# Will this change to a Trainium2 kernel pass its check?

The kernel runs 3 model parts in a row (bitnet, griffin, tinyllama) on the 8 cores of one Trainium2 chip. It is written with Tile and Bass and kept as a source tree under src/, which a build step joins into one file. The check builds it, runs it in the instruction-level simulator with the race detector on, and compares the outputs with a reference. The source before the change passes.

## The change

~~~diff
--- a/src/bitnet/inputs.py
+++ b/src/bitnet/inputs.py
@@ -23,6 +23,8 @@
 def turn(k):
     nc, a = k.nc, k.arena
     x, ident = a["b_xtok"], a["c_ident"]
+    nc.gpsimd.memset(a["b_ss"][:], 1.0)
+    squares(k, (0, 1, 2))
     for i0 in range(0, KC, 3):
         n = min(3, KC - i0)
         ps = a.bank("tp", (128, 3, TOKENS), BF16)
@@ -33,16 +35,15 @@
                 )
         for i in range(n):
             dst, g = a["b_xT"][:, i0 + i, :], k.rows.col("b_ga", i0 + i)
-            if i == 1 and i0 > 6:
+            if (i0 + i) % 2:
                 nc.scalar.activation(dst, ps[:, i, :], ACT.Copy, scale=g)
             else:
                 nc.vector.tensor_scalar_mul(dst, ps[:, i, :], g)
-def squares(k):
+def squares(k, tiles):
     nc, a = k.nc, k.arena
-    ss = a["b_ss"]
-    nc.gpsimd.memset(ss[:], 1.0)
-    for t, (_, n) in enumerate(TILES):
-        nc.scalar.activation(a["b_junk"][:n], a["b_xtok"][:n, t, :], ACT.Square, accum_out=ss[:n, t : t + 1])
+    for t in tiles:
+        n = TILES[t][1]
+        nc.scalar.activation(a["b_junk"][:n], a["b_xtok"][:n, t, :], ACT.Square, accum_out=a["b_ss"][:n, t : t + 1])
 def scale(k):
     spread(k, k.arena["b_rb"][:], rstd(k, k.arena["b_ss"][:], D, EPS), TILES)
 def residual(k):
--- a/src/bitnet/mlp.py
+++ b/src/bitnet/mlp.py
@@ -52,7 +52,8 @@
         for m in range(4):
             banks.append(Sums(k, 1 if m == 3 else 2, n))
             k.marks[f"b_gate{c}"] = feed(m, order[:HALF])
-        r3 = scales(k, c, sums)
+            if m == 1:
+                r3 = scales(k, c, sums)
         feed(0, order[HALF:])
         spread(k, a[f"b_r3{c}"][:], r3, [(0, own), (own, own)])
     def group(m):
--- a/src/bitnet/plan.py
+++ b/src/bitnet/plan.py
@@ -34,8 +34,8 @@
         Buf("b_xrr", (128, OWNS), BF16, B_QKV, B_WO),
         Buf("b_wgu", (128, KC, 2, FFC), BF16, B_QKV, B_MLP),
         Buf("b_wgur", (128, KC, 2, 64), BF16, B_WO, B_MLP),
-        Buf("b_wd", (128, 3, D), BF16, B_MLP, B_DOWN),
-        Buf("b_wdr", (128, D), BF16, B_MLP, B_DOWN),
+        Buf("b_wd", (128, 3, D), BF16, B_WO, B_DOWN),
+        Buf("b_wdr", (128, D), BF16, B_WO, B_DOWN),
         Buf("b_gated", (128, 2, 2, CHUNKS[0][1]), F32, B_MLP, B_MLP),
     ]
     for c, (_, n) in enumerate(CHUNKS):
--- a/src/bitnet/proj.py
+++ b/src/bitnet/proj.py
@@ -27,7 +27,8 @@
     feed = lambda j, heads: sums[j].feed(0, [(outs[j][1](i), moving(k, c, landed, i, outs[j][2])) for i in heads])
     for heads in ARRIVALS[:2]:
         for j in range(3):
-            feed(j, heads)
+            last = feed(j, heads)
+    k.marks.setdefault("b_proj", last)
     for m in range(2):
         feed(m, ARRIVALS[2])
         nc.vector.tensor_add(x1[:, m, :], sums[m].ps[:], a["b_xr"][:, m, t0 : t0 + n])
--- a/src/bitnet/rotary.py
+++ b/src/bitnet/rotary.py
@@ -1,6 +1,7 @@
 from concourse import bass
 from src.bitnet.config import CHUNKS, OWN, SCALE, TILES, TOKENS
 from src.common.cores import BF16
+from src.common.mm import chain
 def tables(k):
     nc, a = k.nc, k.arena
     cs = a["b_cs"]
@@ -31,6 +32,7 @@
     t1, t2 = (a["b_turn"][:, k.turns % 2, i, :n] for i in range(2))
     nc.vector.tensor_mul(t1, ps, a["b_cosT"][:, row, :n])
     nc.vector.tensor_mul(t2, ps, a["b_sinT"][:, row, :n])
-    nc.vector.tensor_add(dst[0:64, :], t1[0:64, :], t2[64:128, :])
-    nc.vector.tensor_add(dst[64:128, :], t1[64:128, :], t2[0:64, :])
+    out = a.bank("acc", (128, n))
+    chain(nc, out[:], [(a["c_ident"][:], t1), (a["c_swap"][:], t2)])
+    nc.scalar.copy(dst, out[:])
 
--- a/src/common/consts.py
+++ b/src/common/consts.py
@@ -7,6 +7,7 @@
     return [
         Buf("c_ident", (128, 128), BF16, *ALWAYS),
         Buf("c_ones", (128, 128), BF16, *ALWAYS),
+        Buf("c_swap", (128, 128), BF16, *ALWAYS),
         Buf("c_ones8", (8, 1), F32, *ALWAYS),
         Buf("c_half", (8, 2), F32, *ALWAYS),
     ]
@@ -17,6 +18,8 @@
     nc.gpsimd.affine_select(
         ident[:], ones[:], pattern=[[-1, 128]], compare_op=ALU.is_equal, fill=0.0, base=0, channel_multiplier=1
     )
+    for h in range(2):
+        nc.gpsimd.tensor_copy(a["c_swap"][:, 64 * h : 64 * h + 64], ident[:, 64 - 64 * h : 128 - 64 * h])
     nc.vector.memset(a["c_ones8"][:], 1.0)
     for h in range(2):
         nc.vector.tensor_reduce(out=a["c_half"][:, h : h + 1], in_=ident[:8, h:8:2], op=ALU.add, axis=k.X)
--- a/src/griffin/gates.py
+++ b/src/griffin/gates.py
@@ -28,7 +28,6 @@
         for j, (name, bias) in enumerate((("g_tr", 2), ("g_ti", 4))):
             b = h[:, bias + m : bias + m + 1]
             nc.scalar.activation(a[name][:, m, :], banks[m][j], ACT.Tanh, bias=b, scale=0.5)
-    for m in range(2):
         s, keep = h[:, m : m + 1], a["g_tr"][:, m, :]
         nc.scalar.activation(keep, keep, ACT.Exp, bias=s, scale=s)
     for m in range(2):
--- a/src/griffin/inputs.py
+++ b/src/griffin/inputs.py
@@ -16,7 +16,8 @@
         for m in range(2):
             banks[j, m] = Sums(k, 1, TOKENS)
             feed(j, m, ORDER[:HALF])
-    scale = Rstd(k, rows, D, EPS)
+        if j == 0:
+            scale = Rstd(k, rows, D, EPS)
     feed(0, 0, ORDER[HALF:])
     scale.spread(rs[:])
     nc.gpsimd.memset(a["g_u"][:, :, : TAPS - 1], 0.0)
--- a/src/griffin/mlp.py
+++ b/src/griffin/mlp.py
@@ -20,7 +20,8 @@
         return last
     for m in range(GROUPS):
         feed(m, ORDER[:HALF])
-    scale = Rstd(k, rows, D, EPS)
+        if m == 1:
+            scale = Rstd(k, rows, D, EPS)
     for m in range(GROUPS):
         k.marks[f"g_gate{m}"] = feed(m, ORDER[HALF:])
         if m == 0:
--- a/src/schedule.py
+++ b/src/schedule.py
@@ -51,7 +51,6 @@
             tinyllama_in = griffin(k, griffin_in)
             tinyllama(k, *tinyllama_in)
 def bitnet_attention(k):
-    b_inputs.squares(k)
     k.rows.turn(k, first=True)
     b_inputs.turn(k)
     b_att.masks(k)
@@ -79,6 +78,9 @@
     for c in range(2):
         b_proj.project(k, c, mixes)
         x1.append(b_proj.hand_out(k, c))
+        if c == 0:
+            k.stream.hold(k.marks["b_proj"])
+            b_mlp.load_down(k)
     g_gates.constants(k)
     k.arena.enter(stages.B_MLP)
     for c in range(2):
@@ -97,7 +99,7 @@
     return x
 def load_griffin(k):
     k.stream.hold(k.marks["b_gate0"])
-    for load in (b_mlp.load_down, g_in.load, g_gates.load, g_proj.load, g_mlp.load):
+    for load in (g_in.load, g_gates.load, g_proj.load, g_mlp.load):
         load(k)
 def griffin(k, x):
     u = g_in.branches(k, *x)
~~~

## Review

The diff moves b_wd and b_wdr in src/bitnet/plan.py from stage B_MLP to B_WO. This look reads the whole plan: which tiles are live in B_WO, and how are lifetimes declared?

~~~text
$ cat -n src/bitnet/plan.py | sed -n '1,70p'
1	from concourse import bass
2	from src.bitnet.config import CHUNKS, D, DH, FFC, KC, MAIN, MIX, OWN, OWNS, TOKENS
3	from src.common.arena import Buf
4	from src.common.cores import BF16, F32
5	from src.common.stages import B_ATT, B_DOWN, B_MLP, B_QKV, B_WO, G_GATE, G_IN, G_WO
6	def buffers():
7	    out = [
8	        Buf("b_xtok", (128, 3, D), BF16, B_QKV, B_QKV),
9	        Buf("b_junk", (128, D), BF16, B_QKV, B_QKV),
10	        Buf("b_xT", (128, KC, TOKENS), BF16, B_QKV, B_QKV),
11	        Buf("b_ss", (128, 3), F32, B_QKV, B_QKV),
12	        Buf("b_rb", (128, TOKENS), F32, B_QKV, B_QKV),
13	        Buf("b_cs", (128, 3, 4, 64), BF16, B_QKV, B_QKV),
14	        Buf("b_cosT", (128, 3, TOKENS), F32, B_QKV, B_QKV),
15	        Buf("b_sinT", (128, 3, TOKENS), F32, B_QKV, B_QKV),
16	        Buf("b_turn", (128, 2, 2, TOKENS), BF16, B_QKV, B_QKV),
17	        Buf("b_wkv", (128, KC, 2, DH), BF16, B_QKV, B_QKV),
18	        Buf("b_wq", (128, KC, 3 * DH), BF16, B_QKV, B_QKV),
19	        Buf("b_vT", (128, TOKENS), BF16, B_QKV, B_QKV),
20	        Buf("b_kT", (128, 2, TOKENS), BF16, B_QKV, B_WO),
21	        Buf("b_v", (128, 2, 3 * DH), BF16, B_QKV, B_WO),
22	        Buf("b_qT", (128, 2, TOKENS), BF16, B_QKV, B_ATT),
23	        Buf("b_qsT", (128, OWNS), BF16, B_QKV, B_ATT),
24	        Buf("b_mask", (128, 128 + TOKENS), BF16, B_QKV, B_ATT),
25	        Buf("b_p", (128, 4, TOKENS), BF16, B_ATT, B_ATT),
26	        Buf("b_pT", (128, 3, 3, 128), BF16, B_ATT, B_ATT),
27	        Buf("b_sm", (128, 3, 8), F32, B_ATT, B_ATT),
28	        Buf("b_mix", (128, MIX), BF16, B_ATT, B_MLP),
29	        Buf("b_wom", (128, KC, MAIN), BF16, B_QKV, B_WO),
30	        Buf("b_wor", (128, KC, 128), BF16, B_QKV, B_WO),
31	        Buf("b_xrtok", (128, 3, MAIN), BF16, B_QKV, B_WO),
32	        Buf("b_xrrtok", (128, 2, 128), BF16, B_QKV, B_WO),
33	        Buf("b_xr", (128, 2, TOKENS), BF16, B_QKV, B_WO),
34	        Buf("b_xrr", (128, OWNS), BF16, B_QKV, B_WO),
35	        Buf("b_wgu", (128, KC, 2, FFC), BF16, B_QKV, B_MLP),
36	        Buf("b_wgur", (128, KC, 2, 64), BF16, B_WO, B_MLP),
37	        Buf("b_wd", (128, 3, D), BF16, B_MLP, B_DOWN),
38	        Buf("b_wdr", (128, D), BF16, B_MLP, B_DOWN),
39	        Buf("b_gated", (128, 2, 2, CHUNKS[0][1]), F32, B_MLP, B_MLP),
40	    ]
41	    for c, (_, n) in enumerate(CHUNKS):
42	        own, c = OWN[c], str(c)
43	        out += [
44	            Buf("b_x1" + c, (128, 2, n), F32, B_WO, G_IN),
45	            Buf("b_x1r" + c, (128, own), F32, B_WO, G_IN),
46	            Buf("b_sq" + c, (128, 2, n), BF16, B_WO, B_MLP),
47	            Buf("b_sqr" + c, (128, own), BF16, B_WO, B_MLP),
48	            Buf("b_xg0" + c, (128, n), BF16, B_WO, B_DOWN),
49	            Buf("b_xg1" + c, (128, n), BF16, B_WO, B_DOWN),
50	            Buf("b_xgr" + c, (128, own), BF16, B_WO, B_DOWN),
51	            Buf("b_st" + c, (1, n + own), F32, B_WO, B_DOWN),
52	            Buf("b_r3" + c, (128, n), F32, B_MLP, B_MLP),
53	            Buf("b_hid" + c, (128, 3, n), BF16, B_MLP, B_DOWN),
54	            Buf("b_hidr" + c, (128, n), BF16, B_WO, B_DOWN),
55	            Buf("b_part" + c, (128, 16 * n + 8 * own), BF16, B_DOWN, G_GATE),
56	            Buf("b_y" + c, (128, 2, n), BF16, G_IN, G_WO),
57	            Buf("b_yr" + c, (128, own), BF16, G_IN, G_IN),
58	            Buf("b_ytok" + c, (own, 2, MAIN), BF16, G_IN, G_WO),
59	            Buf("b_yrtok" + c, (own, 128), BF16, G_IN, G_WO),
60	        ]
61	    return out
62	def rows(r):
63	    r.add("b_ga", 128, KC, lambda k: k.ins["bitnet_g_a"].rearrange("(i q) -> i q", q=128))
64	    gm = lambda k, q: k.ins["bitnet_g_m"].rearrange("(i q) -> i q", q=q)
65	    r.add("b_gm", 256, 1, lambda k: gm(k, 256)[bass.ds(k.cores.rank, 1), :])
66	    r.add("b_gmr", 128, 1, lambda k: gm(k, 128)[bass.ds(k.cores.pair + 16, 1), :])
67	def landings(k):
68	    return [k.arena[n][:] for n in ("b_kT", "b_v")]
~~~

src/bitnet/plan.py gives stage spans: at B_WO live are b_kT, b_wom, b_wor, b_wgu, b_wgur and others, with b_turn at line 16 in BF16; banks and placement are not shown there. The diff and the plan use the arena and its stages: where are the arena class and its enter and bank methods defined, and where are the stages entered?

~~~text
$ grep -rnE 'class |\.enter\(|\.bank\(|def (bank|enter|place|hold|load|chain|feed)|"(acc|tp)"|\.marks' src
src/main.py:12:BANKS = {"acc": 5, "tp": 2, "misc": 1}
src/griffin/gates.py:4:def load(k):
src/griffin/gates.py:26:                k.marks["g_gates"] = banks[m].feed(j, [(own_columns(w[:, i, j, :], m), x[i]) for i in part])
src/griffin/proj.py:5:def load(k):
src/griffin/inputs.py:5:def load(k):
src/griffin/inputs.py:13:    def feed(j, m, part):
src/griffin/mlp.py:7:def load(k):
src/griffin/mlp.py:10:def load_down(k):
src/griffin/mlp.py:17:    def feed(m, part):
src/griffin/mlp.py:25:        k.marks[f"g_gate{m}"] = feed(m, ORDER[HALF:])
src/schedule.py:70:    k.arena.enter(stages.B_ATT)
src/schedule.py:72:    k.arena.enter(stages.B_WO)
src/schedule.py:83:    k.arena.enter(stages.B_MLP)
src/schedule.py:86:    k.arena.enter(stages.B_DOWN)
src/schedule.py:91:    k.arena.enter(stages.G_IN)
src/schedule.py:98:def load_griffin(k):
src/schedule.py:99:    k.stream.hold(k.marks["b_gate0"])
src/schedule.py:104:    k.arena.enter(stages.G_GATE)
src/schedule.py:106:    k.stream.hold(k.marks["g_gates"])
src/schedule.py:109:    k.arena.enter(stages.G_WO)
src/schedule.py:112:    k.arena.enter(stages.G_MLP)
src/schedule.py:114:    k.stream.hold(k.marks["g_gate0"])
src/schedule.py:117:    k.arena.enter(stages.G_DOWN)
src/schedule.py:122:    k.arena.enter(stages.T_QKV)
src/schedule.py:129:    k.arena.enter(stages.T_ATT)
src/schedule.py:135:    k.arena.enter(stages.T_WO)
src/common/sums.py:18:    k.marks["added"] = sums.feed(0, [(ident, landed[:, r * n : (r + 1) * n]) for r in range(8)])
src/common/mm.py:5:def chain(nc, out, terms):
src/common/mm.py:15:class Sums:
src/common/mm.py:19:        self.ps = k.arena.bank("acc", (128, groups * n))
src/common/mm.py:20:    def feed(self, group, terms):
src/common/landing.py:11:class Landing:
src/common/cores.py:5:class Cores:
src/common/outputs.py:3:class Outputs:
src/common/outputs.py:13:        ps = a.bank("tp", (tile, tiles, 256), BF16)
src/common/arena.py:7:class Buf:
src/common/arena.py:24:def place(bufs, limit=SBUF_BYTES):
src/common/arena.py:41:class Arena:
src/common/arena.py:48:    def enter(self, stage):
src/common/arena.py:57:    def bank(self, tag, shape, dtype=mybir.dt.float32):
(93 lines in all)
~~~

The grep put placement and the enter and bank methods in src/common/arena.py and the bank counts in src/main.py:12, where acc is 5, tp 2 and misc 1. This look reads src/common/arena.py: how is placement made, what does enter allow, and what limits the bytes?

~~~text
$ cat -n src/common/arena.py | sed -n '1,75p'
1	from dataclasses import dataclass
2	from concourse import mybir
3	SBUF_BYTES = 203 * 1024
4	ALIGN = 32
5	SIZE = {mybir.dt.bfloat16: 2, mybir.dt.float32: 4, mybir.dt.int32: 4}
6	@dataclass(frozen=True)
7	class Buf:
8	    name: str
9	    shape: tuple
10	    dtype: object
11	    first: int
12	    last: int
13	    @property
14	    def bytes(self):
15	        n = SIZE[self.dtype]
16	        for s in self.shape[1:]:
17	            n *= s
18	        return -(-n // ALIGN) * ALIGN
19	ORDERS = (
20	    lambda b: (-b.bytes, b.first, b.name),
21	    lambda b: (-b.bytes * (b.last - b.first + 1), b.name),
22	    lambda b: (-min(b.last - b.first, 8), -b.bytes, b.name),
23	)
24	def place(bufs, limit=SBUF_BYTES):
25	    plans = [_place(bufs, order) for order in ORDERS]
26	    end, offsets = min(plans, key=lambda p: p[0])
27	    assert end <= limit, f"SBUF plan: ends at {end} bytes, limit {limit}"
28	    return offsets
29	def _place(bufs, order):
30	    done, offsets = [], {}
31	    for b in sorted(bufs, key=order):
32	        taken = sorted((o, o + c.bytes) for c, o in done if c.first <= b.last and b.first <= c.last)
33	        at = 0
34	        for lo, hi in taken:
35	            if at + b.bytes <= lo:
36	                break
37	            at = max(at, hi)
38	        done.append((b, at))
39	        offsets[b.name] = at
40	    return max(o + b.bytes for b, o in done), offsets
41	class Arena:
42	    def __init__(self, sbuf, psum, bufs):
43	        self.sbuf, self.psum = sbuf, psum
44	        self.bufs = {b.name: b for b in bufs}
45	        assert len(self.bufs) == len(bufs), "two buffers share a name"
46	        self.offsets = place(bufs)
47	        self.tiles, self.stage = {}, 0
48	    def enter(self, stage):
49	        assert stage > self.stage
50	        self.stage = stage
51	    def __getitem__(self, name):
52	        b = self.bufs[name]
53	        assert b.first <= self.stage <= b.last, f"{name}: stages {b.first} to {b.last}, used in {self.stage}"
54	        if name not in self.tiles:
55	            self.tiles[name] = self.sbuf.tile(list(b.shape), b.dtype, name=name, offset=self.offsets[name])
56	        return self.tiles[name]
57	    def bank(self, tag, shape, dtype=mybir.dt.float32):
58	        return self.psum[tag].tile(list(shape), dtype, name=f"ps_{tag}", tag=tag)
~~~

The diff moves the call of b_mlp.load_down in src/schedule.py and adds a k.stream.hold before it; src/common/arena.py holds placement. This look reads src/schedule.py: in which order do the stages, loads and the squares, turn and projection calls stand?

~~~text
$ cat -n src/schedule.py | sed -n '1,80p'
1	from concourse import mybir
2	from src.bitnet import attention as b_att
3	from src.bitnet import inputs as b_inputs
4	from src.bitnet import mlp as b_mlp
5	from src.bitnet import output as b_out
6	from src.bitnet import plan as b_plan
7	from src.bitnet import proj as b_proj
8	from src.bitnet import qkv as b_qkv
9	from src.bitnet import rotary as b_rot
10	from src.bitnet.config import SHARED
11	from src.common import consts, landing, norms, stages
12	from src.common.cores import Cores
13	from src.common.exchange import Exchange
14	from src.common.rows import Rows
15	from src.common.weave import weave
16	from src.griffin import gates as g_gates
17	from src.griffin import handover as g_hand
18	from src.griffin import inputs as g_in
19	from src.griffin import mlp as g_mlp
20	from src.griffin import output as g_out
21	from src.griffin import plan as g_plan
22	from src.griffin import proj as g_proj
23	from src.tinyllama import attention as t_att
24	from src.tinyllama import cache as t_cache
25	from src.tinyllama import output as t_out
26	from src.tinyllama import plan as t_plan
27	from src.tinyllama import qkv as t_qkv
28	from src.tinyllama import rotary as t_rot
29	ENGINE = mybir.EngineType
30	ORDERED = {ENGINE.PE, ENGINE.Activation, ENGINE.DVE, ENGINE.Pool, ENGINE.SP}
31	def buffers(rows):
32	    own = consts.buffers() + rows.buffers() + landing.buffers() + norms.buffers()
33	    return own + b_plan.buffers() + g_plan.buffers() + t_plan.buffers()
34	def vectors():
35	    rows = Rows()
36	    for add in (b_plan.rows, g_plan.rows, t_plan.rows):
37	        add(rows)
38	    return rows
39	def run(k):
40	    with k.tc.manual_schedule(engines=ORDERED):
41	        k.rows.load_rows(k, first=True)
42	        b_inputs.load(k)
43	        b_inputs.load_tables(k)
44	        k.cores = Cores(k.nc)
45	        b_qkv.load(k)
46	        b_proj.load(k)
47	        consts.make(k)
48	        with Exchange(k, k.landing.aps() + b_plan.landings(k) + k.outputs.aps()) as k.exchange:
49	            mixes = bitnet_attention(k)
50	            griffin_in = bitnet_mlp(k, mixes)
51	            tinyllama_in = griffin(k, griffin_in)
52	            tinyllama(k, *tinyllama_in)
53	def bitnet_attention(k):
54	    b_inputs.squares(k)
55	    k.rows.turn(k, first=True)
56	    b_inputs.turn(k)
57	    b_att.masks(k)
58	    k.rows.load_rows(k)
59	    b_inputs.load_residual(k)
60	    kv = b_qkv.kv(k)
61	    b_inputs.scale(k)
62	    b_rot.tables(k)
63	    b_mlp.load(k)
64	    q0 = b_qkv.q(k, 0)
65	    b_qkv.trade(k, kv)
66	    b_rot.query_tables(k)
67	    b_qkv.turn_q(k, 0, q0)
68	    for head in (1, SHARED):
69	        b_qkv.turn_q(k, head, b_qkv.q(k, head))
70	    k.arena.enter(stages.B_ATT)
71	    mixes = b_att.attention(k)
72	    k.arena.enter(stages.B_WO)
73	    k.rows.turn(k)
74	    b_inputs.residual(k)
75	    return mixes
76	def bitnet_mlp(k, mixes):
77	    b_mlp.pair_up(k)
78	    x1, y = [], {}
79	    for c in range(2):
80	        b_proj.project(k, c, mixes)
~~~

Placement in src/common/arena.py:24-40 keeps apart tiles whose stages overlap, picks the plan with the least end, and limits it to the 203 * 1024 bytes of line 3; src/schedule.py:53-75 gives the order of the attention stage, and lines past 80 were not printed. The moved b_wd lives in B_DOWN too; this grep asks which lines in src/bitnet carry the projection load.

~~~text
$ grep -rnE '^[A-Z_]+(, [A-Z_]+)* = |Sums\(|\.bank\(|chain\(|rotate\(|turn|marks|^def ' src/bitnet
src/bitnet/proj.py:6:ARRIVALS = tuple([i for i in range(KC) if i % HPP in hs] for hs in ((0, 3), (1, 4), (2,)))
src/bitnet/proj.py:7:def load(k):
src/bitnet/proj.py:12:def moving(k, c, landed, i, own):
src/bitnet/proj.py:18:        return landed[2][:, cores, at : at + mine]
src/bitnet/proj.py:20:    return landed[h % 3][:, 2 * pair + h // 3, cols]
src/bitnet/proj.py:21:def project(k, c, landed):
src/bitnet/proj.py:26:    sums = [Sums(k, 1, width) for width, _, _ in outs]
src/bitnet/proj.py:38:def hand_out(k, c):
src/bitnet/proj.py:50:    return landed, share_sums(k, f"b_x1{c}", st[:])
src/bitnet/config.py:1:D = 2560
src/bitnet/config.py:2:KC = D // 128
src/bitnet/config.py:3:DH = 128
src/bitnet/config.py:4:HPP = 5
src/bitnet/config.py:5:SHARED = 2
src/bitnet/config.py:6:GROUPS = 4
src/bitnet/config.py:7:TOKENS = 320
src/bitnet/config.py:8:CHUNKS = ((0, 256), (256, 64))
src/bitnet/config.py:9:OWN = (128, 32)
src/bitnet/config.py:10:OWNS = sum(OWN)
src/bitnet/config.py:11:TILES = ((0, 128), (128, 128), (256, 64))
src/bitnet/config.py:12:MIX = 2 * TOKENS + OWNS
src/bitnet/config.py:13:MAIN = 256
src/bitnet/config.py:15:FF = 3456
src/bitnet/config.py:16:FFC = FF // 8
src/bitnet/config.py:17:SCALE = 0.088388348
src/bitnet/config.py:18:EPS = 1e-06
src/bitnet/config.py:19:TAIL = 16 * CHUNKS[0][1] + 8 * OWN[0]
src/bitnet/output.py:3:def output(k, c):
src/bitnet/output.py:6:    k.outputs.turn(tok[:], a[f"b_y{c}"][:])
src/bitnet/output.py:7:    ps = a.bank("tp", (own, 128), BF16)
src/bitnet/output.py:12:        return land[first : first + own, col : col + 128]
src/bitnet/inputs.py:7:def load(k):
src/bitnet/inputs.py:10:def load_tables(k):
src/bitnet/inputs.py:15:def load_residual(k):
src/bitnet/inputs.py:23:def turn(k):
src/bitnet/inputs.py:28:        ps = a.bank("tp", (128, 3, TOKENS), BF16)
src/bitnet/inputs.py:40:def squares(k):
src/bitnet/inputs.py:46:def scale(k):
src/bitnet/inputs.py:48:def residual(k):
src/bitnet/inputs.py:52:        ps = a.bank("tp", (128, TOKENS), BF16)
(101 lines in all)
~~~

The grep stopped at 40 lines and did not show the query, key or down-load code; it showed src/bitnet/config.py:11 with a third tile of 64 tokens, and CHUNKS at line 8. The diff adds an acc bank in rotary.py, and the count of acc banks is 5. This look at src/bitnet/qkv.py asks: how many acc tiles are live when turn_q and trade run?

~~~text
$ cat -n src/bitnet/qkv.py | sed -n '1,75p'
1	from concourse import bass
2	from src.bitnet import rotary
3	from src.bitnet.config import CHUNKS, DH, KC, OWN, OWNS, SHARED, TILES, TOKENS
4	from src.common.cores import BF16
5	from src.common.mm import chain, side_by_side
6	from src.common.layout import in_blocks
7	def load(k):
8	    a, half, pair = k.arena, k.cores.half, k.cores.pair
9	    w = {n: in_blocks(k.ins["bitnet_w_" + n]) for n in "kvq"}
10	    for i in range(0, KC, 10):
11	        for j, name in enumerate("kv"):
12	            k.stream.load(a["b_wkv"][:, i : i + 10, j, :], w[name][:, i : i + 10, bass.ds((pair + half) * DH, DH)])
13	    for i in range(0, KC, 10):
14	        k.stream.load(a["b_wq"][:, i : i + 10, :], w["q"][:, i : i + 10, bass.ds(half * 2 * DH, 3 * DH)], packet=6 * DH)
15	def kv(k):
16	    nc, a = k.nc, k.arena
17	    xT, w = a["b_xT"], a["b_wkv"]
18	    ps = [a.bank("acc", (128, TOKENS)) for _ in range(2)]
19	    side_by_side(
20	        nc, [p[:] for p in ps], [[(w[:, i, j, :], xT[:, i, :]) for j in range(2)] for i in range(KC)]
21	    )
22	    return ps
23	def trade(k, ps):
24	    nc, a = k.nc, k.arena
25	    rotary.turn(k, a["b_kT"][:, 0, :], ps[0][:], 0)
26	    nc.vector.tensor_mul(a["b_vT"][:], ps[1][:], a["b_rb"][:])
27	    v, vs = a["b_v"], a.bank("tp", (128, 3 * DH), BF16)
28	    for t, (t0, n) in enumerate(TILES):
29	        nc.tensor.transpose(vs[:n, t * DH : (t + 1) * DH], a["b_vT"][:, t0 : t0 + n], a["c_ident"][:])
30	    parts = ((128, slice(0, 2 * DH)), (TILES[2][1], slice(2 * DH, 3 * DH)))
31	    for n, cols in parts:
32	        nc.scalar.copy(v[:n, 0, cols], vs[:n, cols])
33	    k.exchange.to_sibling(
34	        (a["b_kT"][:, 1, :], a["b_kT"][:, 0, :]), *((v[:n, 1, cols], v[:n, 0, cols]) for n, cols in parts)
35	    )
36	def q(k, head):
37	    a, half = k.arena, k.cores.half
38	    xT = a["b_xT"]
39	    cols = bass.ds((1 - half) * 2 * DH, DH) if head == SHARED else bass.ds(half * DH + head * DH, DH)
40	    w = a["b_wq"][:, :, cols]
41	    ps = a.bank("acc", (128, OWNS if head == SHARED else TOKENS))
42	    if head != SHARED:
43	        chain(k.nc, ps[:], ((w[:, i, :], xT[:, i, :]) for i in range(KC)))
44	        return ps
45	    for c, ((t0, _), own) in enumerate(zip(CHUNKS, OWN)):
46	        tokens, at = bass.ds(half * own + t0, own), c * OWN[0]
47	        chain(k.nc, ps[:, at : at + own], ((w[:, i, :], xT[:, i, tokens]) for i in range(KC)))
48	    return ps
49	def turn_q(k, head, ps):
50	    a = k.arena
51	    dst = a["b_qsT"][:] if head == SHARED else a["b_qT"][:, head, :]
52	    rotary.turn(k, dst, ps[:], 2 if head == SHARED else 1)
~~~

At src/bitnet/qkv.py:18 two acc banks are live, line 41 adds one for q0, and the turn in trade adds one, which is 2 + 1 + 1 = 4 of the 5. Next, load_down moves to between the projections of chunk 0 and chunk 1, and scales moves in src/bitnet/mlp.py. Which banks does scales take beside the four sums, and which tiles does load_down write?

~~~text
$ cat -n src/bitnet/mlp.py | sed -n '1,80p'
1	from src.bitnet.config import CHUNKS, D, EPS, FFC, KC, MAIN, OWN, REM0, TAIL
2	from src.common.layout import HALF, ORDER, chunks, in_blocks, in_runs
3	from src.common.mm import ACT, Sums, chain
4	from src.common.norms import rstd, spread
5	from src.common.sums import added, partial, scatter
6	def load(k):
7	    a = k.arena
8	    for j, name in enumerate(("gate", "up")):
9	        w = k.ins["bitnet_w_" + name]
10	        k.stream.load(a["b_wgu"][:, :16, j, :], in_runs(w[:REM0, :], 16), packet=2 * FFC)
11	        k.stream.load(a["b_wgu"][:, 16:, j, :], in_blocks(w[REM0:, :]), packet=2 * FFC)
12	def load_down(k):
13	    a, w = k.arena, k.ins["bitnet_w_down"]
14	    k.nc.gpsimd.memset(a["b_wdr"][:], 0.0)
15	    for m in range(3):
16	        k.stream.load(a["b_wd"][:, m, :], w[m * 128 : (m + 1) * 128, :])
17	    k.stream.load(a["b_wdr"][16:64, :], w[384:FFC, :])
18	def pair_up(k):
19	    for j in range(2):
20	        k.nc.gpsimd.tensor_copy(k.arena["b_wgur"][:, :, j, :], k.arena["b_wgu"][:, :, j, FFC - 64 :])
21	    for c in range(2):
22	        k.nc.gpsimd.memset(k.arena[f"b_hidr{c}"][64:, :], 0.0)
23	def scales(k, c, sums):
24	    n, own, a = CHUNKS[c][1], OWN[c], k.arena
25	    ps = a.bank("misc", (own, 4))
26	    for h in range(2):
27	        terms = [(sums[:, h * own : (h + 1) * own], a["c_ones8"][:]), (sums[:, n:], a["c_half"][:, h : h + 1])]
28	        chain(k.nc, ps[:, h : h + 1], terms)
29	    return rstd(k, ps[:, :2], D, EPS, cube=True)
30	def gated(k, dst, c, turn, gate, up):
31	    nc, a = k.nc, k.arena
32	    p, n = dst.shape
33	    relu, act = (a["b_gated"][:p, turn % 2, j, :n] for j in range(2))
34	    nc.scalar.activation(relu, gate, ACT.Relu)
35	    nc.vector.tensor_mul(act, relu, up)
36	    nc.vector.tensor_mul(relu, relu, a[f"b_r3{c}"][:p])
37	    nc.vector.tensor_mul(dst, act, relu)
38	def gate_up(k, c, landed, sums):
39	    a, n, own = k.arena, CHUNKS[c][1], OWN[c]
40	    w, wr = a["b_wgu"], a["b_wgur"][:].rearrange("p i j n -> p i (j n)")
41	    rest = landed[:, 16 * n :].rearrange("p (j b t) -> p j b t", j=4, b=2)
42	    rhs = chunks(landed, n) + [rest[:, j] for j in range(4)]
43	    order = [*ORDER, *range(16, KC)]
44	    banks = []
45	    def feed(m, part):
46	        if m == 3:
47	            return banks[m].feed(0, [(wr[:, i, :], rhs[i]) for i in part])
48	        for j in range(2):
49	            last = banks[m].feed(j, [(w[:, i, j, m * 128 : (m + 1) * 128], rhs[i]) for i in part])
50	        return last
51	    def first():
52	        for m in range(4):
53	            banks.append(Sums(k, 1 if m == 3 else 2, n))
54	            k.marks[f"b_gate{c}"] = feed(m, order[:HALF])
55	        r3 = scales(k, c, sums)
56	        feed(0, order[HALF:])
57	        spread(k, a[f"b_r3{c}"][:], r3, [(0, own), (own, own)])
58	    def group(m):
59	        if m:
60	            feed(m, order[HALF:])
61	        gated(k, a[f"b_hid{c}"][:, m, :], c, m, banks[m][0], banks[m][1])
62	    def last():
63	        feed(3, order[HALF:])
64	        up = a["b_gated"][64:128, 0, 1, :n]
65	        k.nc.scalar.copy(up, banks[3].ps[64:128, :])
66	        relu, act = a["b_gated"][:64, 0, 0, :n], a["b_gated"][:64, 1, 0, :n]
67	        k.nc.scalar.activation(relu, banks[3].ps[:64, :], ACT.Relu)
68	        k.nc.vector.tensor_mul(act, relu, up)
69	        k.nc.vector.tensor_mul(relu, relu, a[f"b_r3{c}"][:64])
70	        k.nc.vector.tensor_mul(a[f"b_hidr{c}"][:64], act, relu)
71	    return [first] + [lambda m=m: group(m) for m in range(3)] + [last]
72	def down(k, c):
73	    a, n, own = k.arena, CHUNKS[c][1], OWN[c]
74	    hid, hidr, w, wr, part = a[f"b_hid{c}"], a[f"b_hidr{c}"], a["b_wd"], a["b_wdr"], a[f"b_part{c}"]
75	    def terms(cols):
76	        return [(w[:, m, cols], hid[:, m, :]) for m in range(3)] + [(wr[:, cols], hidr[:])]
77	    jobs = [(8 * n, 8, lambda g, m=m: terms(slice(g * MAIN + m, (g + 1) * MAIN, 2))) for m in range(2)]
78	    jobs.append((8 * own, 4, lambda g: terms(slice(REM0 + g * 128, REM0 + (g + 1) * 128))))
79	    landed, at = [], 0
80	    for width, groups, of in jobs:
~~~

src/bitnet/mlp.py:23-29 shows scales takes one misc bank and returns rstd of it, and load_down at lines 12-17 writes b_wd on the stream and b_wdr by a gpsimd memset and then, in rows 16 to 63, on the stream; the bank of spread was not shown. src/common/landing.py appeared in the grep, and sums come from it. How are landing tiles placed?

~~~text
$ cat -n src/common/landing.py | sed -n '1,75p'
1	from src.common.arena import Buf
2	from src.common.consts import ALWAYS
3	from src.common.cores import BF16, F32
4	SLOT = 6400
5	STATS = 384
6	SLOTS = {"b_mix": 0, "b_x1": 1, "b_sum": 2, "g_x": 0, "g_u": 1, "g_ts": 2, "g_x1": 0, "g_sum": 1, "t_x": 2, "t_mix": 0, "t_y": 1}
7	SUMS = {"b_x10": 0, "b_x11": 1, "g_x": 2, "g_x1": 0, "t_x": 2}
8	def buffers():
9	    out = [Buf(f"l_data{s}", (128, SLOT), BF16, *ALWAYS) for s in range(3)]
10	    return out + [Buf(f"l_sums{s}", (8, STATS), F32, *ALWAYS) for s in range(3)]
11	class Landing:
12	    def __init__(self, k):
13	        self.k = k
14	    def aps(self):
15	        return [self.k.arena[b.name][:] for b in buffers()]
16	    def data(self, name, width, at=0):
17	        return self.k.arena[f"l_data{SLOTS[name]}"][:, at : at + width]
18	    def sums(self, name, width):
19	        return self.k.arena[f"l_sums{SUMS[name]}"][:, :width]
~~~

src/common/landing.py:9-10 keeps the landing tiles in the ALWAYS stages, so b_wd cannot share their bytes; arrival ordering was not shown there. src/schedule.py:48 builds Exchange from src/common/exchange.py. Which counts do its sends and waits use, and could an earlier read of sums at m == 1 meet another increment?

~~~text
$ cat -n src/common/exchange.py | sed -n '1,80p'
1	from concourse import mybir
2	from concourse.libnrt import ArmIdentity, get_dma_mask_from_physical
3	from src.common.cores import CORES, GROUP
4	POOL = [mybir.EngineType.Pool]
5	SETS = 40
6	UNSETTLED = 2
7	ENGINES = 8
8	PHYSICAL = {(arm.node_id_4, arm.logical): int(arm) % 128 for arm in (ArmIdentity(i, n=512) for i in range(512))}
9	class Exchange:
10	    def __init__(self, k, landings):
11	        self.k, self.landings, self.pending = k, landings, []
12	    def __enter__(self):
13	        self.scope = self.k.tc.collective(replica_groups=GROUP, shared_outs=self.landings, sems=2 * SETS)
14	        self.cc = self.scope.__enter__()
15	        self.free = list(zip(self.cc.sems[::2], self.cc.sems[1::2]))
16	        return self
17	    def __exit__(self, *error):
18	        if error[0] is None:
19	            self._settle(0)
20	        return self.scope.__exit__(*error)
21	    def _settle(self, keep):
22	        while len(self.pending) > keep:
23	            sem, count, sources = self.pending.pop(0)
24	            self.cc.wait_inc(sem, count, acquire_for_writing=sources, block_collective=True)
25	    def _sent(self, read, count, sources):
26	        self.pending.append((read, count, sources))
27	        self._settle(UNSETTLED)
28	    def gather(self, *moves):
29	        self._broadcast(moves, "repeat")
30	    def scatter(self, *moves):
31	        self._broadcast(moves, "rearrange")
32	    def _broadcast(self, moves, kind):
33	        (sem, read), total, sources = self.free.pop(0), 0, []
34	        for dst, src, pattern, *plain in moves:
35	            total += self.cc.remote_dma_broadcast_einops(dst, src, remote_sem=sem, local_sem=read, **{kind: pattern})
36	            sources += plain or [src]
37	        self.cc.wait_inc(sem, total, acquire=[m[0] for m in moves])
38	        self._sent(read, self.k.nc.gpsimd.remote_dma_broadcast_local_sem_inc * len(moves), sources)
39	    def to_sibling(self, *moves):
40	        sem, read = self.free.pop(0)
41	        for arm in self.k.tc.SwitchCoreId(POOL, n=128):
42	            self._send(arm, arm.pa.phys ^ 1, sem, read, moves)
43	        self._sent(read, ENGINES * len(moves), [m[1] for m in moves])
44	        self.cc.wait_inc(sem, ENGINES * len(moves), acquire=[m[0] for m in moves])
45	    def to_first(self, *moves):
46	        sem, read = self.free.pop(0)
47	        for arm in self.k.tc.SwitchCoreId(POOL, n=512):
48	            rank = arm.logical % CORES
49	            first = PHYSICAL[arm.node_id_4, arm.logical - rank]
50	            self._send(arm, first, sem, read, [(dst(rank), src) for dst, src in moves])
51	            if rank == 0:
52	                total = ENGINES * len(moves) * CORES
53	                self.cc.wait_inc(sem, total, acquire=[dst(r) for dst, _ in moves for r in range(CORES)])
54	        self._sent(read, ENGINES * len(moves), [m[1] for m in moves])
55	    def _send(self, arm, target, sem, read, moves):
56	        for dst, src in moves:
57	            self.cc.remote_dma(
58	                dst,
59	                src,
60	                remote_sem=sem,
61	                local_sem=read,
62	                pid=target % CORES,
63	                routing_id=arm.pa.rid,
64	                dma_engine_mask=engines(arm.pa.phys, target),
65	            )
66	def engines(src, dst):
67	    mask = get_dma_mask_from_physical(src, dst)
68	    while mask.bit_count() > ENGINES:
69	        mask &= mask - 1
70	    return mask
~~~

src/common/exchange.py takes a fresh semaphore pair for each exchange (lines 33, 40 and 46), so moving a reader changes no count; lines 21-27 issue the wait on the local semaphore of the oldest pending exchange once more than 2 are pending. The diff also moves Rstd and scales between feeds, and src/schedule.py:11 imports norms. Which PSUM banks and tiles do Rstd, rstd and spread take, and do they reuse a scratch tile?

~~~text
$ cat -n src/common/norms.py | sed -n '1,75p'
1	from src.common.arena import Buf
2	from src.common.consts import ALWAYS
3	from src.common.cores import BF16, F32
4	from src.common.mm import ALU, chain
5	from src.common.rsqrt import rsqrt
6	TILE = 128
7	def buffers():
8	    return [
9	        Buf("n_cols", (TILE, 4, 4), F32, *ALWAYS),
10	        Buf("n_diag", (TILE, 2, 2, TILE), BF16, *ALWAYS),
11	    ]
12	def own_sums(k, row, squares):
13	    nc = k.nc
14	    ps, at = k.arena.bank("misc", (1, 512)), 0
15	    for group in squares:
16	        m = group[0].shape[-1]
17	        chain(nc, ps[:, at : at + m], [(k.arena["c_ones"][:, 0:1], sq) for sq in group])
18	        at += m
19	    nc.vector.tensor_copy(row, ps[:, :at])
20	def share_sums(k, name, row):
21	    rows = k.landing.sums(name, row.shape[-1])
22	    k.exchange.gather((rows, row, "R p n -> S (R p) n"))
23	    return rows
24	def tiles(n):
25	    count = n if n <= TILE else n // 2
26	    return [(t, count) for t in range(0, n, count)]
27	def rstd(k, sums, width, eps, cube=False):
28	    p, j = sums.shape
29	    mean, r, step = (k.arena["n_cols"][:p, i, :j] for i in range(3))
30	    k.nc.vector.tensor_scalar(mean, sums, 1.0 / width, eps, op0=ALU.mult, op1=ALU.add)
31	    rsqrt(k, r, mean, step)
32	    if cube:
33	        k.nc.vector.tensor_mul(step, r, r)
34	        k.nc.vector.tensor_mul(r, step, r)
35	    return r
36	def spread(k, out, r, spans):
37	    nc, a = k.nc, k.arena
38	    ps = a.bank("misc", (128, 512))
39	    for j, (t0, n) in enumerate(spans):
40	        hi, lo = (a["n_diag"][:n, j % 2, i, :n] for i in range(2))
41	        ident, col = a["c_ident"][:n, :n], r[:n, j : j + 1]
42	        nc.vector.tensor_scalar_mul(hi, ident, col)
43	        nc.vector.scalar_tensor_tensor(lo, ident, col, hi, op0=ALU.mult, op1=ALU.subtract)
44	        for i, part in enumerate((hi, lo)):
45	            nc.tensor.matmul(ps[:, t0 : t0 + n], lhsT=a["c_ones"][:n, :], rhs=part, start=i == 0, stop=i == 1)
46	    end = spans[-1][0] + spans[-1][1]
47	    nc.scalar.copy(out, ps[:, :end])
48	class Rstd:
49	    def __init__(self, k, rows, width, eps):
50	        self.k, self.spans = k, tiles(rows.shape[-1])
51	        ps, ones = k.arena.bank("misc", (TILE, 4)), k.arena["c_ones8"][:]
52	        for j, (t0, n) in enumerate(self.spans):
53	            k.nc.tensor.matmul(ps[:n, j : j + 1], lhsT=rows[:, t0 : t0 + n], rhs=ones, start=True, stop=True)
54	        self.r = rstd(k, ps[: self.spans[0][1], : len(self.spans)], width, eps)
55	    def spread(self, out):
56	        spread(self.k, out, self.r, self.spans)
~~~

src/common/norms.py:36-55 draws misc banks, outside the five acc banks, and r in n_cols persists until the spread with no other rstd in the moved stretches of src/bitnet/mlp.py:51-57. The wider b_wd span must still fit the byte limit. The diff takes the load of b_wd out of load_griffin, where it stood first, to an earlier place: which griffin tiles have spans that reach into the bitnet stages?

~~~text
$ cat -n src/griffin/plan.py | sed -n '1,60p'
1	from src.common.arena import Buf
2	from src.common.cores import BF16, F32
3	from src.common.stages import B_MLP, B_WO, G_DOWN, G_GATE, G_IN, G_MLP, G_WO, T_ATT, T_QKV, T_WO
4	from src.griffin.config import CHUNKS, D, FFC, KC, MAIN, TAPS, TOKENS
5	VECTORS = ("g_a", "b_y", "b_u", "rate", "b_r", "b_i", "b_o", "g_m")
6	PAIR = (128, 2, TOKENS)
7	def buffers():
8	    out = [
9	        Buf("g_wyu", (128, KC, 2, MAIN), BF16, B_MLP, G_IN),
10	        Buf("g_wri", (128, KC, 2, MAIN), BF16, B_MLP, G_GATE),
11	        Buf("g_wo", (128, KC, MAIN), BF16, B_MLP, G_WO),
12	        Buf("g_wgu", (128, KC, 2, FFC), BF16, B_MLP, G_MLP),
13	        Buf("g_wd", (128, FFC // 128, D), BF16, G_MLP, G_DOWN),
14	        Buf("g_half", (128, 8), F32, B_WO, G_GATE),
15	        Buf("g_xg0", (128, TOKENS), BF16, G_IN, G_GATE),
16	        Buf("g_xg1", (128, TOKENS), BF16, G_IN, G_GATE),
17	        Buf("g_sq", PAIR, BF16, G_IN, G_MLP),
18	        Buf("g_st", (1, TOKENS), F32, G_IN, G_GATE),
19	        Buf("g_st2", (1, TOKENS), F32, G_WO, G_DOWN),
20	        Buf("g_rs", (128, TOKENS), F32, G_IN, G_IN),
21	        Buf("g_rs2", (128, TOKENS), F32, G_MLP, G_MLP),
22	        Buf("g_tmp", (128, 2, 2, TOKENS), F32, G_IN, G_IN),
23	        Buf("g_u", (128, 2, TAPS - 1 + TOKENS), F32, G_IN, G_IN),
24	        Buf("g_side", PAIR, BF16, G_IN, G_GATE),
25	        Buf("g_uc", PAIR, F32, G_IN, G_GATE),
26	        Buf("g_ub0", (128, TOKENS), BF16, G_IN, G_WO),
27	        Buf("g_ub1", (128, TOKENS), BF16, G_IN, G_WO),
28	        Buf("g_tr", PAIR, F32, G_GATE, G_GATE),
29	        Buf("g_ti", PAIR, F32, G_GATE, G_GATE),
30	        Buf("g_root", PAIR, F32, G_GATE, G_GATE),
31	        Buf("g_trail", PAIR, F32, G_GATE, G_GATE),
32	        Buf("g_ts0", (128, TOKENS), BF16, G_GATE, G_MLP),
33	        Buf("g_ts1", (128, TOKENS), BF16, G_GATE, G_MLP),
34	        Buf("g_x1", PAIR, F32, G_WO, G_DOWN),
35	        Buf("g_x1g0", (128, TOKENS), BF16, G_WO, G_DOWN),
36	        Buf("g_x1g1", (128, TOKENS), BF16, G_WO, G_DOWN),
37	        Buf("g_gated", (128, 2, 2, TOKENS), F32, G_MLP, G_MLP),
38	        Buf("g_hid", (128, FFC // 128, TOKENS), BF16, G_MLP, G_DOWN),
39	    ]
40	    for c, (_, n) in enumerate(CHUNKS):
41	        c = str(c)
42	        out += [
43	            Buf("g_part" + c, (128, 16 * n), BF16, G_DOWN, T_ATT),
44	            Buf("g_y" + c, (128, 2, n), BF16, G_DOWN, T_WO),
45	            Buf("g_ytok" + c, (n // 2, 2, MAIN), BF16, T_QKV, T_WO),
46	        ]
47	    return out
48	def rows(r):
49	    for name in VECTORS:
50	        r.add("g_" + name, 256, 1, lambda k, name=name: k.ins["griffin_" + name].rearrange("(o n) -> o n", o=1))
51	    r.add("g_taps", 256, TAPS, lambda k: k.ins["griffin_taps"][:, :])
~~~

src/griffin/plan.py:9-14 starts four griffin weights at B_MLP and g_half at B_WO, so b_wd gains neighbours from B_WO alone; the KC, FFC and tinyllama sizes were not shown, so the exact end stays open. The rotary hunk adds matmuls with c_ident and c_swap. Which tiles, halves and row counts do t1 and t2 hold, and what fills them?

~~~text
$ cat -n src/bitnet/rotary.py | sed -n '1,40p'
1	from concourse import bass
2	from src.bitnet.config import CHUNKS, OWN, SCALE, TILES, TOKENS
3	from src.common.cores import BF16
4	def tables(k):
5	    nc, a = k.nc, k.arena
6	    cs = a["b_cs"]
7	    for q, n in ((slice(0, 2), 128), (slice(2, 3), 64)):
8	        nc.gpsimd.tensor_copy(cs[:n, q, 1, :], cs[:n, q, 0, :])
9	        nc.gpsimd.tensor_scalar_mul(cs[:n, q, 3, :], cs[:n, q, 2, :], -1.0)
10	    for i, name in enumerate(("b_cosT", "b_sinT")):
11	        ps = a.bank("tp", (128, TOKENS), BF16)
12	        for t, (t0, n) in enumerate(TILES):
13	            nc.tensor.transpose(
14	                ps[:, t0 : t0 + n],
15	                cs[:n, t, 2 * i : 2 * i + 2, :].rearrange("t h e -> t (h e)"),
16	                a["c_ident"][:n, :n],
17	            )
18	        nc.vector.tensor_mul(a[name][:, 0, :], a["b_rb"][:], ps[:])
19	def query_tables(k):
20	    a = k.arena
21	    for name in ("b_cosT", "b_sinT"):
22	        t = a[name]
23	        k.nc.gpsimd.tensor_scalar_mul(t[:, 1, :], t[:, 0, :], SCALE)
24	        for c, ((t0, _), own) in enumerate(zip(CHUNKS, OWN)):
25	            at = c * OWN[0]
26	            k.nc.vector.tensor_copy(t[:, 2, at : at + own], t[:, 1, bass.ds(k.cores.half * own + t0, own)])
27	def turn(k, dst, ps, row):
28	    nc, a = k.nc, k.arena
29	    n = dst.shape[-1]
30	    k.turns = getattr(k, "turns", -1) + 1
31	    t1, t2 = (a["b_turn"][:, k.turns % 2, i, :n] for i in range(2))
32	    nc.vector.tensor_mul(t1, ps, a["b_cosT"][:, row, :n])
33	    nc.vector.tensor_mul(t2, ps, a["b_sinT"][:, row, :n])
34	    nc.vector.tensor_add(dst[0:64, :], t1[0:64, :], t2[64:128, :])
35	    nc.vector.tensor_add(dst[64:128, :], t1[64:128, :], t2[0:64, :])
~~~

src/bitnet/rotary.py:29-35 shows full 128-row operands, and lines 9-18 put the signs into b_sinT, so the identity and swap products form the same two half sums. Open are the exact SBUF end, the code of the stream hold, and the tile tracking of reused bytes. Does the check of the changed kernel confirm that none of the named hazards fires?

## Verdict

1. Rotary: PE now adds t1 and swapped t2. In c_swap columns 0-63 select rows 64-127 and the reverse, equal to rotary.py:34-35; the minus sign is in b_sinT (line 9). Both operands stay BF16.
2. Banks: qkv.py:18 and 41 hold 2 + 1 acc tiles; the tile of turn makes 4 of 5 (main.py:12) in trade and 5 after it. Later requests reuse tiles whose readers were issued before. No deadlock is seen.
3. Squares: b_ss is set to 1.0 before them, so the rows above the 64 tokens of the third tile (config.py:11) are defined for rstd.
4. scales and Rstd draw misc banks (mlp.py:25, norms.py:38, 51). The value r in n_cols has no other rstd before its spread in mlp.py:51-57. Each exchange has its own semaphore pair (exchange.py:33), so no count moves.
5. b_wd and b_wdr: arena.py:32 separates them from everything live in B_WO. b_kT, b_v and b_mix, remote or sent, are live there, and landing tiles are ALWAYS. Bytes of older tiles rely on Tile's tracking, which was not read: open, likely safe. The mark b_proj precedes the hold.
6. The hazard that weighs most is the 203 KiB limit. Large griffin weights start at B_MLP (griffin/plan.py:9-12), where b_wd was already live, so the peak likely stays. The end was not computed: open.
7. Gates: the exponential of each m follows its own tanh; the values stay the same.

Forecast: passes.

## The check

~~~text
tile_stack_bitnet_griffin_tinyllama.py: 41 modules, 1674 lines
Relative error of output 0 in the simulator: 5.388e-03
Relative error of output 1 in the simulator: 6.934e-03
Relative error of output 2 in the simulator: 6.990e-03
1 passed
~~~

## What the pass rests on

The check passed, with relative errors from 5.388e-03 to 6.990e-03, so none of the named hazards fired. The open points on placement and tracking stay unread. The changed turn in src/bitnet/inputs.py sets b_ss before squares; does the read of b_ss in scale fail when that memset is taken away?

The moved memset of b_ss to 1.0, issued in turn before squares, defines the rows that no square writes. The third tile of TILES has 64 tokens (src/bitnet/config.py:11), so squares fills rows 0 to 63 of column 2, while scale passes the full 128 by 3 tile to rstd, whose first tensor_scalar reads it. Without the memset, rows 64 to 127 of column 2 are unwritten when rstd reads them, and the check should report an uninitialized read.

~~~diff
--- a/src/bitnet/inputs.py
+++ b/src/bitnet/inputs.py
@@ -23,7 +23,6 @@
 def turn(k):
     nc, a = k.nc, k.arena
     x, ident = a["b_xtok"], a["c_ident"]
-    nc.gpsimd.memset(a["b_ss"][:], 1.0)
     squares(k, (0, 1, 2))
     for i0 in range(0, KC, 3):
         n = min(3, KC - i0)
~~~

A bad read: the simulator likely stops with an uninitialized read of b_ss at the tensor_scalar of rstd in src/common/norms.py:30, on the cores of the run, and not a race or a deadlock.

~~~text
tile_stack_bitnet_griffin_tinyllama.py: 41 modules, 1673 lines
E   concourse.bass_interp.WorkerFailure: Worker process crashed during simulation: 1 (exit code 1), 2 (exit code 1), 3 (exit code 1), 4 (exit code 1), 5 (exit code 1), 6 (exit code 1), 7 (exit code 1), 8 (exit code 1)
E   Worker 1 raised RuntimeError: Attempt to read data for sbuf tensor b_ss_166 (id: 28) accessed memory that's partially uninitialized [len(self.mem_ids) = 155]
E   caused by RuntimeError: in instruction I-330: OpDebugInfo(OpDebugInfoData { op_name: None, tensorizer_id: None, filename: Some("tile_stack_bitnet_griffin_tinyllama.py"), lineno: Some(585), bass_funcname: Some("common_norms__rstd"), kernel_name: Some("test_tile_stack_bitnet_griffin_tinyllama:timed_kernel"), 
E   (The other workers' errors are in this exception's `raised`, and on stderr.)
1 failed
~~~

## Why

The pass rests in part on the gpsimd memset of b_ss to 1.0, which the change moves into turn in src/bitnet/inputs.py, still ahead of the squares. The third tile in src/bitnet/config.py:11 has 64 tokens, so squares writes only rows 0 to 63 of column 2, while scale hands all of b_ss to rstd. With the memset removed, all eight workers crashed, and worker 1 reported a partially uninitialized read of b_ss in common_norms__rstd. The runs do not isolate the order of memset and squares, nor the other edits, such as the earlier load into b_wd and b_wdr. In these runs, the full-tile read of b_ss held with the 1.0 fill issued before the partial row writes, and failed with the fill absent.

Read before the verdict: src/bitnet/plan.py:1-70, src/common/arena.py:1-75, src/schedule.py:1-80, src/bitnet/qkv.py:1-75, src/bitnet/mlp.py:1-80, src/common/landing.py:1-75, src/common/exchange.py:1-80, src/common/norms.py:1-75, src/griffin/plan.py:1-60, src/bitnet/rotary.py:1-40.
